# Will this change to a Trainium2 kernel pass its check?

The kernel runs 3 model parts in a row (loftr, wavlm, wan) on the 8 cores of one Trainium2 chip. It is written with Tile and Bass and kept as a source tree under src/, which a build step joins into one file. The check builds it, runs it in the instruction-level simulator with the race detector on, and compares the outputs with a reference. The source before the change passes.

## The change

~~~diff
--- a/src/common/fmnorm.py
+++ b/src/common/fmnorm.py
@@ -5,7 +5,7 @@
         Buf(f"{name}_xb", (P, kt, t), BF16, stage, stage),
         Buf(f"{name}_c", (P, kt, t), F32, stage, stage),
         Buf(f"{name}_sq", (P, kt, t), BF16, stage, stage),
-        Buf(f"{name}_r", (P, 2, t), F32, stage, stage),
+        Buf(f"{name}_r", (P, t), F32, stage, stage),
     ]
 def feature_sum(k, src, what):
     kt, t = src.shape[1], src.shape[2]
@@ -20,29 +20,33 @@
 def inv_root(k, out, total, n, eps):
     k.nc.scalar.activation(out=out, in_=total, func=ACT.Ln, scale=1.0 / n, bias=k.consts.scalar[eps])
     k.nc.scalar.activation(out=out, in_=out, func=ACT.Exp, scale=-0.5)
+def halves(kt):
+    return slice(0, kt // 2), slice(kt // 2, kt)
 def layernorm(k, name, x, out, eps, gain=None, bias=None, xb=None, wide=None, fill=()):
     nc, (kt, t) = k.nc, x.shape[1:]
     n = kt * P
     c, sq, r = (k.tile(f"{name}_{s}") for s in ("c", "sq", "r"))
     if xb is None:
         xb = k.tile(f"{name}_xb")[:]
-        nc.scalar.copy(out=xb, in_=x)
+        for s in halves(kt):
+            nc.scalar.copy(out=xb[:, s, :], in_=x[:, s, :])
     total = feature_sum(k, xb, "sum")
     for work in fill[:1]:
         work()
-    nc.vector.scalar_tensor_tensor(out=c[:], in0=across(total[:], kt), scalar=-1.0 / n, in1=x, op0=ALU.mult, op1=ALU.add)
-    nc.scalar.activation(out=sq[:], in_=c[:], func=ACT.Square)
+    for s in halves(kt):
+        nc.vector.scalar_tensor_tensor(out=c[:, s, :], in0=across(total[:], kt // 2), scalar=-1.0 / n, in1=x[:, s, :], op0=ALU.mult, op1=ALU.add)
+        nc.scalar.activation(out=sq[:, s, :], in_=c[:, s, :], func=ACT.Square)
     total = feature_sum(k, sq[:], "sqs")
     for work in fill[1:]:
         work()
-    inv_root(k, r[:, 0, :], total[:], n, eps)
+    inv_root(k, r[:], total[:], n, eps)
     if gain is None:
-        nc.vector.tensor_tensor(out=out, in0=c[:], in1=across(r[:, 0, :], kt), op=ALU.mult)
+        for s in halves(kt):
+            nc.vector.tensor_tensor(out=out[:, s, :], in0=c[:, s, :], in1=across(r[:], kt // 2), op=ALU.mult)
         return
-    nc.vector.tensor_tensor(out=c[:], in0=c[:], in1=across(r[:, 0, :], kt), op=ALU.mult)
-    first = out if wide is None else wide
     for i in range(kt):
-        nc.vector.tensor_scalar(out=first[:, i, :], in0=c[:, i, :], scalar1=gain[:, i : i + 1], scalar2=bias[:, i : i + 1], op0=ALU.mult, op1=ALU.add)
+        nc.vector.scalar_tensor_tensor(out=c[:, i, :], in0=c[:, i, :], scalar=gain[:, i : i + 1], in1=r[:], op0=ALU.mult, op1=ALU.mult)
+        nc.scalar.activation(out=out[:, i, :], in_=c[:, i, :], func=ACT.Identity, bias=bias[:, i : i + 1])
     if wide is not None:
-        nc.scalar.copy(out=out, in_=wide)
+        nc.gpsimd.tensor_tensor(out=wide, in0=c[:], in1=down(bias, t), op=ALU.add)
 
--- a/src/common/order.py
+++ b/src/common/order.py
@@ -1,8 +1,14 @@
 from src.common.kernel import F32, P
 def stage(k):
     k.tc.no_sync_barrier()
-def warm(k, n):
-    ps = k.spare.tile([P, 512], F32, "warm")
+def warm(k, n, behind=None):
+    rhs = k.consts.table if behind is None else behind
+    ps = k.spare.tile([P, rhs.shape[1]], F32, "warm")
     for _ in range(n):
-        k.nc.tensor.matmul(ps[:], k.consts.ones, k.consts.table, start=True, stop=True)
+        k.nc.tensor.matmul(ps[:], k.consts.ones[0 : rhs.shape[0], :], rhs, start=True, stop=True)
+def flat(tile, n=512):
+    view = tile[:]
+    if len(view.shape) == 3:
+        view = view.rearrange("p a b -> p (a b)")
+    return view[:, 0:n]
 
--- a/src/common/stream.py
+++ b/src/common/stream.py
@@ -9,7 +9,7 @@
     queue: str = "sync"
 def short(dst, src):
     n = src.shape[-1]
-    if len(src.shape) == 1 or n <= RUN:
+    if len(src.shape) < 3 or n <= RUN:
         return [(dst, src)]
     lead = (slice(None),) * (len(src.shape) - 1)
     return [(dst[(*lead, slice(a, min(a + RUN, n)))], src[(*lead, slice(a, min(a + RUN, n)))]) for a in range(0, n, RUN)]
--- a/src/common/tokenmlp.py
+++ b/src/common/tokenmlp.py
@@ -10,6 +10,13 @@
             for j, (lhsT, rhs) in enumerate(pairs):
                 k.mark = k.nc.tensor.matmul(ps[:, i, :], lhsT, rhs, start=j == 0, stop=j == len(pairs) - 1)
         done(a, ps)
+def adding(k, out, res):
+    def done(a, ps):
+        m = ps.shape[1]
+        for s in (slice(0, m // 2), slice(m // 2, m)):
+            to = slice(a + s.start, a + s.stop)
+            k.nc.vector.tensor_tensor(out=out[:, to, :], in0=ps[:, s, :], in1=res[:, to, :], op=ALU.add)
+    return done
 def cols(w, kt, n):
     return w[:, kt, n * P : (n + 1) * P]
 def gelu_into(k, pre, hid, bias):
--- a/src/loftr/plan.py
+++ b/src/loftr/plan.py
@@ -24,11 +24,11 @@
         Buf("l_p1", (P, TILES, T), BF16, "l.attn", "l.attn"),
         Buf("l_send", (WIDE, 8, OWN), BF16, "l.attn", "l.attn"),
         Buf("l_got", (WIDE, 8, OWN), BF16, "l.attn", "l.proj"),
-        Buf("l_wo", (WIDE, 8, KT * P), BF16, "l.attn", "l.proj"),
+        Buf("l_wo", (WIDE, 8, KT * P), BF16, "start", "l.proj"),
         Buf("l_x1", (P, KT, OWN), F32, "l.proj", "l.mlp"),
         Buf("l_h2", (P, KT, OWN), BF16, "l.proj", "l.mlp"),
         Buf("l_wup", (P, KT, HIDDEN), BF16, "start", "l.mlp"),
-        Buf("l_wdn", (P, HIDDEN // P, KT * P), BF16, "l.proj", "l.mlp"),
+        Buf("l_wdn", (P, HIDDEN // P, KT * P), BF16, "start", "l.mlp"),
         Buf("l_pre", (P, HIDDEN // P, OWN), F32, "l.mlp", "l.mlp"),
         Buf("l_hid", (P, HIDDEN // P, OWN), BF16, "l.mlp", "l.mlp"),
         Buf("l_y", (P, KT, HEAD), BF16, "l.mlp", "w.proj"),
@@ -43,10 +43,10 @@
     def rows(name):
         return lambda k, t: [(t[:], k.ins[name].rearrange("(kt p) c -> p kt c", p=P))]
     return [
-        *(Load(f"l_in{i}", x_rows(i), "scalar") for i in range(TILES)),
+        *(Load(f"l_in{i}", x_rows(i)) for i in range(TILES)),
         Load("l_wqkv", lambda k, t: headsplit.weight_pieces(k, t, D, *(k.ins[f"loftr_w_{c}"] for c in "qkv"))),
         Load("l_own", own_rows),
-        Load("l_wo", lambda k, t: headsplit.head_rows(t[0:D], k.ins["loftr_w_o"], D) + headsplit.half_rows(t[D:WIDE], k.ins["loftr_w_o"], D), "scalar"),
+        Load("l_wo", lambda k, t: headsplit.head_rows(t[0:D], k.ins["loftr_w_o"], D) + headsplit.half_rows(t[D:WIDE], k.ins["loftr_w_o"], D)),
         Load("l_wup", rows("loftr_w_mup")),
         Load("l_wdn", rows("loftr_w_mdown")),
     ]
--- a/src/loftr/tail.py
+++ b/src/loftr/tail.py
@@ -7,10 +7,7 @@
     got, wo, x1 = k.tile("l_got"), k.tile("l_wo"), k.tile("l_x1")
     def pairs(n):
         return ((wo[:, r, n * P : (n + 1) * P], got[:, r, :]) for r in range(8))
-    def done(a, ps):
-        span = slice(a, a + ps.shape[1])
-        k.nc.vector.tensor_tensor(out=x1[:, span, :], in0=ps[:], in1=k.tile("l_res")[:, span, :], op=ALU.add)
-    tokenmlp.project(k, pairs, KT, OWN, done)
+    tokenmlp.project(k, pairs, KT, OWN, tokenmlp.adding(k, x1, k.tile("l_res")))
     fmnorm.layernorm(k, "l_ln2", x1[:], k.tile("l_h2")[:], EPS, cols["g_m"], cols["b_m"], fill=fill)
 def mlp(k, cols):
     h, wup, wdn, hid = k.tile("l_h2"), k.tile("l_wup"), k.tile("l_wdn"), k.tile("l_hid")
--- a/src/schedule.py
+++ b/src/schedule.py
@@ -3,7 +3,7 @@
 from src.common.arena import Arena, Banks
 from src.common.exchange import Exchange
 from src.common.kernel import Kernel
-from src.common.order import stage, warm
+from src.common.order import flat, stage, warm
 from src.common.stream import Stream
 from src.loftr import attention as l_attention
 from src.loftr import norm as l_norm
@@ -49,14 +49,12 @@
     stage(k)
     l_attention.project(k, cols)
     stage(k)
-    k.stream.at("l.attn", k.mark)
     gate = l_attention.run(k)
     stage(k)
     k.stream.at("l.proj", gate)
-    warm(k, 14)
-    l_tail.project(k, cols, fill=[lambda: warm(k, 3), lambda: warm(k, 3)])
+    warm(k, 16, flat(k.tile("l_send")))
+    l_tail.project(k, cols, fill=[lambda: warm(k, 5), lambda: warm(k, 6)])
     stage(k)
-    k.stream.at("l.mlp", k.mark)
     l_tail.mlp(k, cols)
     k.gate = l_tail.hand_over(k)
 def wavlm(k):
@@ -68,27 +66,26 @@
     n_modulation.silu(k, k.n_cols)
     w_attention.bias_tiles(k)
     stage(k)
-    warm(k, 16)
+    warm(k, 20, flat(k.tile("l_y"), 384))
     w_attention.project(k, cols)
     stage(k)
-    k.stream.at("w.attn", k.mark)
     gate = w_attention.run(k)
     stage(k)
     k.stream.at("w.proj", gate)
     l_tail.output(k)
-    warm(k, 12)
-    w_tail.project(k, cols, fill=[lambda: warm(k, 3), lambda: n_modulation.make(k, k.n_cols, 0)])
+    n_modulation.make(k, k.n_cols, 0)
+    warm(k, 12, flat(k.tile("w_send")))
+    w_tail.project(k, cols, fill=[lambda: warm(k, 5), lambda: warm(k, 6)])
     stage(k)
-    k.stream.at("w.mlp", k.mark)
     w_tail.up(k, cols)
     stage(k)
     n_modulation.derive_first(k)
     n_weights.effective(k)
     w_tail.down_and_add(k)
     stage(k)
-    w_tail.norm(k, cols, fill=[lambda: warm(k, 3), lambda: n_weights.biases(k, k.n_cols)])
+    w_tail.norm(k, cols, fill=[lambda: warm(k, 5), lambda: n_weights.biases(k, k.n_cols)])
     stage(k)
-    k.gate = n_tail.first_norm(k, fill=[lambda: warm(k, 3), lambda: n_memory.turn(k)])
+    k.gate = n_tail.first_norm(k, fill=[lambda: warm(k, 5), lambda: n_memory.turn(k)])
 def wan(k):
     cols = k.n_cols
     stage(k)
@@ -112,19 +109,18 @@
     n_modulation.derive_others(k, cols)
     n_tail.residual(k)
     n_memory.scale(k)
-    warm(k, 12)
+    warm(k, 12, flat(k.tile("n_sendB")))
     stage(k)
     n_tail.project(k)
     stage(k)
-    k.stream.at("n.query", k.mark)
-    n_tail.queries(k, cols)
+    n_tail.queries(k, cols, fill=lambda: warm(k, 6))
     stage(k)
     n_cross.run(k)
     stage(k)
-    n_tail.output(k, cols, fill=[lambda: warm(k, 3), lambda: warm(k, 6)])
+    n_tail.output(k, cols, fill=[lambda: warm(k, 5), lambda: warm(k, 8)])
     stage(k)
     w_tail.store_output(k)
-    warm(k, 12)
+    warm(k, 16, flat(k.tile("n_h")))
     n_mlp.up(k, cols)
     stage(k)
     n_mlp.down_parts(k)
--- a/src/wan/mlp.py
+++ b/src/wan/mlp.py
@@ -36,6 +36,6 @@
             k.nc.tensor.matmul(ps[:], k.consts.eye, got[:, j, r], start=r == 0, stop=r == 7)
         k.nc.vector.tensor_tensor(out=t[:, span, :], in0=ps[:], in1=down(gate[:, span], OWN), op=ALU.mult)
         k.nc.vector.tensor_tensor(out=y[:, span, :], in0=t[:, span, :], in1=x2[:, span, :], op=ALU.add)
-    collect(k, "n", y[:])
-    store(k, "n", k.outs[2])
+        collect(k, f"n{j}", y[:, span, :])
+        store(k, f"n{j}", k.outs[2][:, j * PER * P : (j + 1) * PER * P])
 
--- a/src/wan/plan.py
+++ b/src/wan/plan.py
@@ -8,8 +8,8 @@
 QKV = 4 * D + WIDE
 def early():
     return [
-        Buf("n_wmod0", (P, KT, MODS[0] * P), BF16, "w.proj", "w.mlp"),
-        Buf("n_wmod1", (P, KT, MODS[1] * P), BF16, "n.qkv", "n.rope"),
+        Buf("n_wmod0", (P, KT, MODS[0] * P), BF16, "w.qkv", "w.mlp"),
+        Buf("n_wmod1", (P, KT, MODS[1] * P), BF16, "w.proj", "n.rope"),
         Buf("n_silu", (P, KT), BF16, "w.qkv", "n.rope"),
         Buf("n_modown0", (P, MODS[0]), F32, "w.proj", "w.mlp"),
         Buf("n_modown1", (P, MODS[1]), F32, "n.rope", "n.attn"),
@@ -17,10 +17,10 @@
         Buf("n_mod1", (P, 8, MODS[1]), F32, "n.rope", "n.out"),
         *(Buf(f"n_modx{i}", (P, KT), F32, "n.attn" if i else "w.proj", "n.out") for i in range(4)),
         Buf("n_shift", (P, KT), BF16, "w.proj", "n.qkv"),
-        Buf("n_mem", (P, KT * P), BF16, "w.mlp", "n.qkv"),
+        Buf("n_mem", (P, KT * P), BF16, "w.proj", "n.qkv"),
         Buf("n_memT", (P, KT, P), BF16, "w.norm", "n.qkv"),
-        Buf("n_wck", (P, KT, GROUP * D), BF16, "w.mlp", "n.qkv"),
-        Buf("n_wcv", (P, KT, GROUP * D), BF16, "w.mlp", "n.qkv"),
+        Buf("n_wck", (P, KT, GROUP * D), BF16, "w.proj", "n.qkv"),
+        Buf("n_wcv", (P, KT, GROUP * D), BF16, "w.proj", "n.qkv"),
         Buf("n_bcv", (1, GROUP * D), BF16, "start", "n.qkv"),
         Buf("n_bv", (1, WIDE), BF16, "start", "n.qkv"),
         Buf("n_bveff", (1, WIDE), BF16, "w.norm", "n.qkv"),
@@ -33,7 +33,7 @@
         Buf("n_ckr", (P, 2, P), F32, "n.proj", "n.proj"),
         Buf("n_ck", (P, 8, GROUP, P), BF16, "n.rope", "n.cross"),
         Buf("n_cv", (P, 8, GROUP * D), BF16, "n.rope", "n.cross"),
-        Buf("n_trig", (P, 2, TILES, D // 2), BF16, "w.mlp", "n.qkv"),
+        Buf("n_trig", (P, 2, TILES, D // 2), BF16, "w.proj", "n.qkv"),
         Buf("n_trig2", (P, 2, TILES, D // 2, 2), BF16, "n.qkv", "n.qkv"),
         Buf("n_cos", (P, T), BF16, "n.qkv", "n.rope"),
         Buf("n_sin", (P, T), BF16, "n.qkv", "n.rope"),
@@ -68,7 +68,7 @@
     pairs = HEADS // 2
     return [
         Buf("n_woA", (D, 8, F), BF16, "n.qkv", "n.proj"),
-        Buf("n_woB", (D // 2, 8, F), BF16, "n.rope", "n.proj"),
+        Buf("n_woB", (D // 2, 8, F), BF16, "n.qkv", "n.proj"),
         Buf("n_wcq", (P, KT, F), BF16, "n.rope", "n.proj"),
         Buf("n_wco", (P, KT, F), BF16, "n.proj", "n.co"),
         Buf("n_res", (P, KT, OWN), F32, "n.proj", "n.proj"),
@@ -86,14 +86,14 @@
         Buf("n_x2", (P, KT, OWN), F32, "n.co", "n.out"),
         Buf("n_h", (P, KT, OWN), BF16, "n.co", "n.up"),
         Buf("n_hT", (P, SENDS, 8, KT // SENDS, OWN), BF16, "n.co", "n.up"),
-        Buf("n_wup", (P, KT, UP), BF16, "n.query", "n.up"),
-        Buf("n_wdn", (P, len(UP_TILES), F), BF16, "n.query", "n.down"),
+        Buf("n_wup", (P, KT, UP), BF16, "n.proj", "n.up"),
+        Buf("n_wdn", (P, len(UP_TILES), F), BF16, "n.proj", "n.down"),
         Buf("n_hid", (P, len(UP_TILES), T), BF16, "n.up", "n.down"),
         Buf("n_part", (P, SENDS, 8, KT // SENDS, OWN), BF16, "n.down", "n.out"),
         Buf("n_parts", (P, SENDS, 8, KT // SENDS, OWN), BF16, "n.down", "n.out"),
         Buf("n_y", (P, KT, OWN), BF16, "n.out", "n.out"),
         Buf("n_ysum", (P, KT, OWN), F32, "n.out", "n.out"),
-    ] + fmnorm.plan("n_ln1", HALF, OWN, "w.norm") + fmnorm.plan("n_ln2", KT, OWN, "n.co") + collect.plan("n", OWN, KT, "n.out", "n.out")
+    ] + fmnorm.plan("n_ln1", HALF, OWN, "w.norm") + fmnorm.plan("n_ln2", KT, OWN, "n.co") + [b for i in range(SENDS) for b in collect.plan(f"n{i}", OWN, KT // SENDS, "n.out", "n.out")]
 def buffers():
     return early() + attention() + tail() + vectors.plan("n", 104, "start", "w.qkv", "n.out")
 def mod_slice(k, group):
@@ -102,7 +102,10 @@
 def mod_columns(k, tile, group):
     return [(tile[:], k.ins["wan_w_mod"][:, mod_slice(k, group)].rearrange("(kt p) c -> p kt c", p=P))]
 def first_loads():
-    return [Load("n_wmod0", lambda k, t: mod_columns(k, t, 0))]
+    return [
+        Load("n_wmod0", lambda k, t: mod_columns(k, t, 0)),
+        Load("n_wraw", lambda k, t: headsplit.weight_pieces(k, t, D, *(k.ins[f"wan_w_{c}"] for c in "qkv"))),
+    ]
 def loads():
     def rows(name):
         return lambda k, t: [(t[:], k.ins[name].rearrange("(kt p) c -> p kt c", p=P))]
@@ -111,14 +114,13 @@
     def down_rows(k, t):
         return [(t[0:n, i, :], k.ins["wan_w_down"][a : a + n, :]) for i, (a, n) in enumerate(UP_TILES)]
     return [
-        Load("n_wraw", lambda k, t: headsplit.weight_pieces(k, t, D, *(k.ins[f"wan_w_{c}"] for c in "qkv"))),
         Load("n_trig", trig),
         Load("n_mem", lambda k, t: [(t[:], k.ins["wan_mem"][:, :])]),
         Load("n_wck", rows("wan_w_ck")),
         Load("n_wcv", rows("wan_w_cv")),
         Load("n_wmod1", lambda k, t: mod_columns(k, t, 1)),
         Load("n_woA", lambda k, t: headsplit.head_rows(t[:], k.ins["wan_w_o"], D)),
-        Load("n_woB", lambda k, t: headsplit.half_rows(t[:], k.ins["wan_w_o"], D), "scalar"),
+        Load("n_woB", lambda k, t: headsplit.half_rows(t[:], k.ins["wan_w_o"], D)),
         Load("n_wcq", rows("wan_w_cq")),
         Load("n_wco", rows("wan_w_co")),
         Load("n_wup", rows("wan_w_up")),
--- a/src/wan/tail.py
+++ b/src/wan/tail.py
@@ -25,23 +25,22 @@
         k.nc.vector.tensor_tensor(out=x1[:, span, :], in0=x1[:, span, :], in1=res[:, span, :], op=ALU.add)
         k.nc.scalar.copy(out=k.tile("n_x1b")[:, span, :], in_=x1[:, span, :])
     tokenmlp.project(k, pairs, KT, OWN, done)
-def queries(k, cols):
+def queries(k, cols, fill):
     x, w, raw, sq, r, q = (k.tile(n) for n in ("n_x1b", "n_wcq", "n_cqraw", "n_cqsq", "n_cqr", "n_cq"))
     def done(a, ps):
         span = slice(a, a + ps.shape[1])
         k.nc.vector.tensor_tensor(out=raw[:, span, :], in0=ps[:], in1=down(cols["b_cq"][:, span], OWN), op=ALU.add)
         k.nc.scalar.activation(out=sq[:, span, :], in_=raw[:, span, :], func=ACT.Square)
     tokenmlp.project(k, lambda n: [(tokenmlp.cols(w, i, n), x[:, i, :]) for i in range(KT)], KT, OWN, done)
-    inv_root(k, r[:], feature_sum(k, sq[:], "cq")[:], F, EPS)
+    total = feature_sum(k, sq[:], "cq")
+    fill()
+    inv_root(k, r[:], total[:], F, EPS)
     k.nc.vector.scalar_tensor_tensor(out=raw[:], in0=raw[:], scalar=SCALE, in1=across(r[:], KT), op0=ALU.mult, op1=ALU.mult)
     k.nc.vector.tensor_tensor(out=q[:], in0=raw[:], in1=down(cols["g_cqn"], OWN), op=ALU.mult)
 def output(k, cols, fill=()):
     mix, w, x1, x2 = k.tile("n_cmix"), k.tile("n_wco"), k.tile("n_x1"), k.tile("n_x2")
     k.nc.gpsimd.tensor_tensor(out=x1[:], in0=x1[:], in1=down(cols["b_co"], OWN), op=ALU.add)
-    def done(a, ps):
-        span = slice(a, a + ps.shape[1])
-        k.nc.vector.tensor_tensor(out=x2[:, span, :], in0=ps[:], in1=x1[:, span, :], op=ALU.add)
-    tokenmlp.project(k, lambda n: [(tokenmlp.cols(w, i, n), mix[:, i, :]) for i in range(KT)], KT, OWN, done)
+    tokenmlp.project(k, lambda n: [(tokenmlp.cols(w, i, n), mix[:, i, :]) for i in range(KT)], KT, OWN, tokenmlp.adding(k, x2, x1))
     fmnorm.layernorm(k, "n_ln2", x2[:], k.tile("n_h")[:], EPS, derived(k, GAIN2), mod(k, SHIFT2), fill=fill)
     per, every, own = KT // SENDS, k.tile("n_hT"), k.tile("n_h")
     return k.exchange.together(*(gathering(every[:, i], own[:, i * per : (i + 1) * per, :], "R p k c -> S p R k c") for i in range(SENDS)))
--- a/src/wavlm/plan.py
+++ b/src/wavlm/plan.py
@@ -10,9 +10,9 @@
     b = [
         Buf("w_xT", (P, 8, KT, OWN), BF16, "l.mlp", "w.qkv"),
         Buf("w_xP", (P, KT, T), BF16, "w.qkv", "w.qkv"),
-        Buf("w_wqkv", (P, KT, 4 * D + WIDE), BF16, "l.proj", "w.qkv"),
+        Buf("w_wqkv", (P, KT, 4 * D + WIDE), BF16, "start", "w.qkv"),
         Buf("w_bv", (1, WIDE), BF16, "start", "w.qkv"),
-        Buf("w_hankel", (P, 2, 3 * P), BF16, "l.proj", "w.qkv"),
+        Buf("w_hankel", (P, 2, 3 * P), BF16, "start", "w.qkv"),
         Buf("w_bias", (P, 2, 2, BLOCK), BF16, "w.qkv", "w.attn"),
         Buf("w_q", (P, T), BF16, "w.qkv", "w.attn"),
         Buf("w_k", (P, T), BF16, "w.qkv", "w.attn"),
@@ -21,7 +21,7 @@
         Buf("w_p1", (P, BLOCK // P, T), BF16, "w.attn", "w.attn"),
         Buf("w_send", (WIDE, T), BF16, "w.attn", "w.attn"),
         Buf("w_got", (WIDE, 8, OWN), BF16, "w.attn", "w.proj"),
-        Buf("w_wo", (WIDE, 8, KT * P), BF16, "l.mlp", "w.proj"),
+        Buf("w_wo", (WIDE, 8, KT * P), BF16, "l.proj", "w.proj"),
         Buf("w_res", (P, KT, OWN), F32, "w.qkv", "w.proj"),
         Buf("w_x1", (P, KT, OWN), F32, "w.proj", "w.proj"),
         Buf("w_x2", (P, KT, OWN), F32, "w.proj", "w.mlp"),
@@ -32,9 +32,9 @@
         Buf("w_y", (P, KT, OWN), BF16, "w.norm", "n.proj"),
     ]
     for i in range(UP_PARTS):
-        b.append(Buf(f"w_wup{i}", (P, KT, HIDDEN // UP_PARTS), BF16, ("l.mlp", "w.qkv", "w.qkv")[i], "w.mlp"))
+        b.append(Buf(f"w_wup{i}", (P, KT, HIDDEN // UP_PARTS), BF16, ("l.proj", "l.proj", "w.qkv")[i], "w.mlp"))
     for i in range(DOWN_PARTS):
-        b.append(Buf(f"w_wdn{i}", (P, HIDDEN // P, KT * P // DOWN_PARTS), BF16, ("w.attn", "w.proj", "w.proj")[i], "w.mlp"))
+        b.append(Buf(f"w_wdn{i}", (P, HIDDEN // P, KT * P // DOWN_PARTS), BF16, ("w.qkv", "w.proj", "w.proj")[i], "w.mlp"))
     b += attend.plan("w", TILES, D, "w.attn") + softmax.plan("w", TILES, BLOCK, "w.attn", biased=True) + fmnorm.plan("w_ln1", KT, OWN, "w.proj")
     b += fmnorm.plan("w_ln2", KT, OWN, "w.norm") + collect.plan("w", OWN, KT, "n.proj", "n.up")
     return b + vectors.plan("w", 72, "start", "w.qkv", "w.mlp")
@@ -56,7 +56,7 @@
     out = [
         Load("w_wqkv", lambda k, t: headsplit.weight_pieces(k, t, D, *(k.ins[f"wavlm_w_{c}"] for c in "qkv"))),
         Load("w_hankel", hankel),
-        Load("w_wo", lambda k, t: headsplit.head_rows(t[0:D], k.ins["wavlm_w_o"], D) + headsplit.half_rows(t[D:WIDE], k.ins["wavlm_w_o"], D), "scalar"),
+        Load("w_wo", lambda k, t: headsplit.head_rows(t[0:D], k.ins["wavlm_w_o"], D) + headsplit.half_rows(t[D:WIDE], k.ins["wavlm_w_o"], D)),
     ]
     out += [Load(f"w_wup{i}", block("wavlm_w_up", i, UP_PARTS)) for i in range(UP_PARTS)]
     return out + [Load(f"w_wdn{i}", block("wavlm_w_down", i, DOWN_PARTS)) for i in range(DOWN_PARTS)]
--- a/src/wavlm/tail.py
+++ b/src/wavlm/tail.py
@@ -4,17 +4,12 @@
 from src.common.kernel import ALU, P
 from src.wavlm.config import EPS, HIDDEN, KT, OWN
 from src.wavlm.plan import DOWN_PARTS, UP_PARTS
-def added(k, out, res):
-    def done(a, ps):
-        span = slice(a, a + ps.shape[1])
-        k.nc.vector.tensor_tensor(out=out[:, span, :], in0=ps[:], in1=res[:, span, :], op=ALU.add)
-    return done
 def residual(k, cols):
     k.nc.vector.tensor_tensor(out=k.tile("w_res")[:], in0=k.tile("l_y")[:], in1=down(cols["b_o"], OWN), op=ALU.add)
 def project(k, cols, fill=()):
     got, wo, x1 = k.tile("w_got"), k.tile("w_wo"), k.tile("w_x1")
     pairs = lambda n: ((wo[:, r, n * P : (n + 1) * P], got[:, r, :]) for r in range(8))
-    tokenmlp.project(k, pairs, KT, OWN, added(k, x1, k.tile("w_res")))
+    tokenmlp.project(k, pairs, KT, OWN, tokenmlp.adding(k, x1, k.tile("w_res")))
     fmnorm.layernorm(k, "w_ln1", x1[:], k.tile("w_h")[:], EPS, cols["g_a"], cols["b_a"], wide=k.tile("w_x2")[:], fill=fill)
 def up(k, cols):
     h, x2 = k.tile("w_h"), k.tile("w_x2")
@@ -25,7 +20,7 @@
 def down_and_add(k):
     hid, downs, few = k.tile("w_hid"), [k.tile(f"w_wdn{i}") for i in range(DOWN_PARTS)], KT // DOWN_PARTS
     pairs = lambda n: ((tokenmlp.cols(downs[n // few], i, n % few), hid[:, i, :]) for i in range(HIDDEN // P))
-    tokenmlp.project(k, pairs, KT, OWN, added(k, k.tile("w_x3"), k.tile("w_x2")))
+    tokenmlp.project(k, pairs, KT, OWN, tokenmlp.adding(k, k.tile("w_x3"), k.tile("w_x2")))
 def norm(k, cols, fill=()):
     fmnorm.layernorm(k, "w_ln2", k.tile("w_x3")[:], k.tile("w_y")[:], EPS, cols["g_m"], cols["b_m"], fill=fill)
 def output(k):
~~~

## Review

The change alters tile lifetimes, load queues, stream gates, the fill matmuls and fmnorm. It drops the gates l.attn, l.mlp, w.attn, w.mlp and n.query. How does src/common/stream.py choose what to load at a gate, and in what queue and order?

~~~text
$ cat -n src/common/stream.py | sed -n '1,80p'
1	from dataclasses import dataclass
2	from concourse import mybir
3	DEPTH = 5
4	RUN = 256
5	@dataclass
6	class Load:
7	    name: str
8	    pieces: object
9	    queue: str = "sync"
10	def short(dst, src):
11	    n = src.shape[-1]
12	    if len(src.shape) == 1 or n <= RUN:
13	        return [(dst, src)]
14	    lead = (slice(None),) * (len(src.shape) - 1)
15	    return [(dst[(*lead, slice(a, min(a + RUN, n)))], src[(*lead, slice(a, min(a + RUN, n)))]) for a in range(0, n, RUN)]
16	class Stream:
17	    def __init__(self, k, loads):
18	        self.k, self.loads, self.count = k, loads, 0
19	        self.ring = [k.tc.alloc_semaphore(f"stream{i}") for i in range(DEPTH)]
20	    def at(self, stage, gate=None):
21	        for load in self.loads:
22	            if self.k.arena.bufs[load.name].born == stage:
23	                self.issue(load, gate)
24	                gate = None
25	    def small(self, name, pieces, queue="sync"):
26	        self.section(name, self.k.tile(name), pieces, self.k.tc.alloc_semaphore(name), None, queue)
27	    def issue(self, load, gate=None):
28	        tile = self.k.tile(load.name)
29	        self.section(load.name, tile, list(load.pieces(self.k, tile)), self.ring[self.count % DEPTH], gate, load.queue)
30	        self.count += 1
31	    def section(self, name, tile, pieces, sem, gate, queue):
32	        pieces = [cut for piece in pieces for cut in short(*piece)]
33	        with self.k.tc.tile_critical(name=f"load_{name}", done={(sem, 16 * len(pieces)): [tile[:]]}) as section:
34	            if gate is not None:
35	                info = mybir.DependencyInfo(mybir.DependencyClass.Sync, mybir.DependencyReason.DATA)
36	                self.k.tc.add_manual_dep(section, gate.ins.name, info, reason="queue policy")
37	            for dst, src in pieces:
38	                engine = "sync" if src.regs_read() else queue
39	                getattr(self.k.nc, engine).dma_start(out=dst, in_=src).then_inc(sem, 16)
~~~

The loads of a stage are issued in list order, the gate is handed to the first load alone, and each load signals ring semaphore count modulo 5. Hazards: warm reading l_send and w_send one stage after they die; ring counts. The final stage now collects and stores in parts with new names. What value does SENDS have?

~~~text
$ grep -rnE '^[A-Z_, 0-9]+ = ' src
src/main.py:2:ALL = ("core_a", "core_b", "hbm")
src/main.py:3:PAIR = ("core_a", "core_b")
src/wan/config.py:2:T, MEM, D, F, HIDDEN, HEADS = 512, 256, 128, 1536, 4480, 12
src/wan/config.py:3:KT, HALF, TILES, WIDE = F // P, F // P // 2, T // P, D + D // 2
src/wan/config.py:4:EPS, SCALE = 1e-6, 0.088388348
src/wan/config.py:5:OWN = T // CORES
src/wan/config.py:6:MODS = 2 * KT // CORES, 4 * KT // CORES
src/wan/config.py:7:UP = HIDDEN // CORES
src/wan/config.py:8:UP_TILES = [(a, min(P, UP - a)) for a in range(0, UP, P)]
src/wan/config.py:9:GROUP = 3
src/wan/config.py:10:SENDS = 3
src/wan/config.py:11:SHIFT1, SCALE1, GATE1, SHIFT2, SCALE2, GATE2 = range(6)
src/wan/mlp.py:7:PER = KT // SENDS
src/wan/plan.py:8:QKV = 4 * D + WIDE
src/wan/modulation.py:17:GAIN1, GAIN2, BIAS1, BIAS2 = range(4)
src/wavlm/config.py:2:T, D, F, HIDDEN, BLOCK = 512, 64, 768, 3072, 256
src/wavlm/config.py:3:KT, TILES, WIDE = F // P, T // P, D + D // 2
src/wavlm/config.py:4:EPS, SCALE = 1e-5, 0.125
src/wavlm/config.py:5:OWN = T // CORES
src/wavlm/config.py:6:BIAS_MID = 511
src/wavlm/plan.py:8:UP_PARTS, DOWN_PARTS = 3, 3
src/schedule.py:24:STAGES = ["first", "start", "l.norm", "l.qkv", "l.attn", "l.proj", "l.mlp", "w.qkv", "w.attn", "w.proj", "w.mlp", "w.norm"]
src/common/arena.py:4:BANKS, BANK_BYTES = 8, 2048
src/common/arena.py:5:SBUF_BYTES = 204 * 1024
src/common/arena.py:6:SIZES = {F32: 4, BF16: 2, mybir.dt.int32: 4}
src/common/stream.py:3:DEPTH = 5
src/common/stream.py:4:RUN = 256
src/common/consts.py:5:NAMES = ("eye", "tri", "flip", "swap")
src/common/consts.py:6:SCALARS = (1e-5, 1e-6)
src/common/headsplit.py:3:GROUP = 3
src/common/exchange.py:5:NODE = 128
src/common/exchange.py:6:ARMS = 2 * NODE
src/common/kernel.py:2:F32, BF16 = mybir.dt.float32, mybir.dt.bfloat16
src/common/kernel.py:3:ACT = mybir.ActivationFunctionType
src/common/kernel.py:4:ALU = mybir.AluOpType
src/common/kernel.py:5:AX = mybir.AxisListType
src/common/kernel.py:6:P = 128
src/common/kernel.py:7:CORES = 8
src/common/kernel.py:8:EVERY = [list(range(CORES))]
src/loftr/config.py:2:T, D, F, HIDDEN = 640, 64, 768, 1536
(49 lines in all)
~~~

SENDS is 3. l_send (l.attn) and w_send (w.attn) die before the warm that now reads them. More loads are now born at start against a ring of five. Where does the library treat tile_critical and its done counts?

~~~text
$ grep -rnE 'tile_critical|no_sync_barrier|done=|def add_manual_dep|alloc_semaphore' lib/concourse
(library or docs, not printed)
~~~

Which pages of docs/ describe the release of a tile whose bytes are reused, and a critical section's semaphore?

~~~text
$ grep -rnE 'tile_critical|released|overlap|no_sync_barrier' docs
(library or docs, not printed)
~~~

The greps pointed to docs/trainium-docs/programming-models/02-tile.md lines 36 to 140: line 48 treats tiles placed by offset, line 118 on treats critical sections. What does Tile add for overlapping offset tiles, and what does it refuse?

~~~text
$ cat -n docs/trainium-docs/programming-models/02-tile.md | sed -n '40,68p'
(library or docs, not printed)
~~~

Line 48 of that page says that the first write of a tile placed by offset waits until earlier-written tiles sharing its bytes have been used for the last time, and line 62 says that the compile stops with a deadlock where a single instruction has one tile as input and another tile, placed on those bytes, as output. A late reader of l_send or w_send thus blocks the first write of tiles placed on its bytes. The same grep pointed to lines 118 to 140 of that page for the critical section and done. What does a done count guarantee when several sections signal one semaphore, and how is their order kept?

~~~text
$ cat -n docs/trainium-docs/programming-models/02-tile.md | sed -n '112,191p'
(library or docs, not printed)
~~~

By line 157, a section's increment of a semaphore listed in done= is held back until the count of the section before it has been reached in full; line 174 excepts increments from other cores, and the loads make none. This closes the ring hazard. The next question is how the cross-core moves are ordered, since the collects stand on them. Which engine, semaphores and waits does src/common/exchange.py use?

~~~text
$ cat -n src/common/exchange.py | sed -n '1,80p'
1	from contextlib import contextmanager
2	from concourse import mybir
3	from concourse.libnrt import PhysicalAddress, get_dma_mask_from_physical, logical_to_physical_core_id
4	from src.common.kernel import CORES, EVERY
5	NODE = 128
6	ARMS = 2 * NODE
7	def gathering(dst, src, pattern):
8	    return dst, src, {"repeat": pattern}
9	def scattering(dst, src, pattern):
10	    return dst, src, {"rearrange": pattern}
11	class Round:
12	    def __init__(self, cc):
13	        self.cc, self.n = cc, 0
14	    def send(self, transfer):
15	        dst, src, pattern = transfer
16	        sem = self.cc.sems[self.n]
17	        self.n += 1
18	        inc = self.cc.remote_dma_broadcast_einops(dst, src, remote_sem=sem, **pattern)
19	        self.cc.wait_inc(sem, inc, acquire=[dst])
20	class Exchange:
21	    def __init__(self, k):
22	        self.k = k
23	    @contextmanager
24	    def round(self, dsts, bulk=False):
25	        stream = "bulk" if bulk else None
26	        with self.k.tc.collective(replica_groups=EVERY, shared_outs=list(dsts), sems=len(dsts), stream=stream) as cc:
27	            yield Round(cc)
28	    def together(self, *transfers, bulk=False):
29	        with self.round([t[0] for t in transfers], bulk) as r:
30	            for t in transfers:
31	                r.send(t)
32	        return r.cc.last_trigger
33	    def gather(self, dst, src, pattern, bulk=False):
34	        return self.together(gathering(dst, src, pattern), bulk=bulk)
35	    def scatter(self, dst, src, pattern):
36	        return self.together(scattering(dst, src, pattern))
37	    def to_zero(self, dst, src, stream="zero"):
38	        with self.k.tc.collective(replica_groups=EVERY, shared_outs=[dst], sems=1, stream=stream) as cc:
39	            for arm in self.k.tc.SwitchCoreId([mybir.EngineType.Pool], n=ARMS):
40	                rank = arm.logical % CORES
41	                first = arm.logical - rank
42	                there, mask = self._route(first, rank, arm.node_id_4)
43	                if rank:
44	                    cc.remote_dma(dst[:, rank - 1], src, remote_sem=cc.sems[0], pid=there.pnc, routing_id=there.rid, dma_engine_mask=mask)
45	                else:
46	                    cc.wait_entry_barrier(synchronizes=[dst])
47	                    total = sum(self._route(first, r, arm.node_id_4)[1].bit_count() for r in range(1, CORES))
48	                    cc.wait_inc(cc.sems[0], total, acquire=[dst])
49	    def _route(self, first, rank, node):
50	        here, there = (logical_to_physical_core_id(core, node) for core in (first + rank, first))
51	        return PhysicalAddress.from_phys(there, node_id=node), get_dma_mask_from_physical(here, there)
~~~

The new hazard: three zero-stream rounds now follow back to back with one semaphore each, and rank 0 alone calls wait_entry_barrier. Where does lib decide a collective's semaphores, stream and entry barrier?

~~~text
$ grep -rnE 'entry_barrier|def collective|stream=|_stream|parity|def wait_inc' lib/concourse/tile.py
(library or docs, not printed)
~~~

Line 2266 of tile.py was pointed to. What does collective in tile.py promise between rounds of one stream?

~~~text
$ cat -n lib/concourse/tile.py | sed -n '2264,2343p'
(library or docs, not printed)
~~~

The docstring from line 2337 goes on. What must hold before a slot of the ring, now taken by two more rounds, is used again?

~~~text
$ cat -n lib/concourse/tile.py | sed -n '2337,2416p'
(library or docs, not printed)
~~~

Lines 2363 to 2367 of tile.py ask for alternate_barrier_sems where a body does not tie all cores; src/common/exchange.py line 38 leaves it off, and to_zero sends to core 0 alone. The next question is which rounds precede the last ones and on which stream. Which lines of src/ call together, gather, scatter, collect or to_zero?

~~~text
$ grep -rnE 'together\(|\.gather\(|scatter\(|collect\(k|to_zero|sem_count|manual_schedule|exchange\b' src
src/wan/tail.py:2:from src.common.exchange import gathering
src/wan/tail.py:10:    return k.exchange.gather(k.tile("n_nT")[:], k.tile("n_n")[:], "R p k c -> S p R k c")
src/wan/tail.py:47:    return k.exchange.together(*(gathering(every[:, i], own[:, i * per : (i + 1) * per, :], "R p k c -> S p R k c") for i in range(SENDS)))
src/wan/mlp.py:2:from src.common.exchange import scattering
src/wan/mlp.py:19:    with k.exchange.round([got[:, j] for j in range(SENDS)]) as r:
src/wan/mlp.py:39:    collect(k, "n", y[:])
src/wan/memory.py:2:from src.common.exchange import gathering
src/wan/memory.py:37:    return k.exchange.together(
src/wan/attention.py:2:from src.common.exchange import scattering
src/wan/attention.py:21:    trigger = k.exchange.gather(k.tile("n_sumall")[:], sums[:], "R p i c -> S (R p) i c")
src/wan/attention.py:43:    return k.exchange.together(*(scattering(k.tile(f"n_got{s}")[:], k.tile(f"n_send{s}")[:], "R p (S c) -> S p R c") for s in "AB"))
src/wan/modulation.py:13:    k.exchange.gather(k.tile(f"n_mod{group}")[:], own[:], "R p c -> S p R c", bulk=True)
src/wavlm/tail.py:32:    collect(k, "w", k.tile("w_y")[:])
src/wavlm/attention.py:34:    return k.exchange.scatter(got[:], send[:], "R p (S c) -> S p R c")
src/schedule.py:4:from src.common.exchange import Exchange
src/schedule.py:32:        k.stream, k.exchange = Stream(k, l_plan.loads() + n_plan.first_loads() + w_plan.loads() + n_plan.loads()), Exchange(k)
src/common/collect.py:7:def collect(k, name, y, stream="zero"):
src/common/collect.py:15:    k.exchange.to_zero(others[:], rows[:], stream)
src/common/exchange.py:28:    def together(self, *transfers, bulk=False):
src/common/exchange.py:34:        return self.together(gathering(dst, src, pattern), bulk=bulk)
src/common/exchange.py:35:    def scatter(self, dst, src, pattern):
src/common/exchange.py:36:        return self.together(scattering(dst, src, pattern))
src/common/exchange.py:37:    def to_zero(self, dst, src, stream="zero"):
src/common/kernel.py:15:        self.arena = self.banks = self.spare = self.stream = self.exchange = self.consts = None
src/loftr/tail.py:30:    return k.exchange.gather(k.tile("w_xT")[:], k.tile("l_y")[:], "R p k c -> S p R k c")
src/loftr/tail.py:34:    collect(k, "l", every[:])
src/loftr/attention.py:41:    return k.exchange.scatter(got[:], send[:], "R p S c -> S p R c")
~~~

The last stage decides whether another exchange ties the cores between the collects. What stands in src/wan/mlp.py between the scatter round, each sum and the collect, and where would the three new rounds fall?

~~~text
$ cat -n src/wan/mlp.py | sed -n '1,42p'
1	from src.common.collect import collect, store
2	from src.common.exchange import scattering
3	from src.common.fmnorm import down
4	from src.common.kernel import ACT, ALU, F32, P
5	from src.wan.config import GATE2, KT, OWN, SENDS, UP_TILES
6	from src.wan.modulation import BIAS2, derived, mod
7	PER = KT // SENDS
8	def up(k, cols):
9	    h, w, hid = k.tile("n_hT"), k.tile("n_wup"), k.tile("n_hid")
10	    ps = [k.banks.tile([n, 8, OWN], F32, "up") for _, n in UP_TILES]
11	    for i in range(KT):
12	        for t, (a, n) in enumerate(UP_TILES):
13	            k.nc.tensor.matmul(ps[t][:], w[:, i, a : a + n], h[:, i // PER, :, i % PER, :], start=i == 0, stop=i == KT - 1)
14	    for t, (a, n) in enumerate(UP_TILES):
15	        bias = cols["b_up"][0:n, t : t + 1]
16	        k.nc.scalar.activation(out=hid[0:n, t, :], in_=ps[t][:].rearrange("p r c -> p (r c)"), func=ACT.Gelu_apprx_tanh, bias=bias)
17	def down_parts(k):
18	    w, hid, part, got = k.tile("n_wdn"), k.tile("n_hid"), k.tile("n_part"), k.tile("n_parts")
19	    with k.exchange.round([got[:, j] for j in range(SENDS)]) as r:
20	        for c in range(KT):
21	            ps = k.banks.tile([P, 8, OWN], F32, "down")
22	            for i, (_, n) in enumerate(UP_TILES):
23	                out = ps[:].rearrange("p s c -> p (s c)")
24	                k.nc.tensor.matmul(out, w[0:n, i, c * P : (c + 1) * P], hid[0:n, i, :], start=i == 0, stop=i == len(UP_TILES) - 1)
25	            evacuate = k.nc.scalar.copy if c % 2 else k.nc.vector.tensor_copy
26	            evacuate(out=part[:, c // PER, :, c % PER, :], in_=ps[:])
27	            if c % PER == PER - 1:
28	                r.send(scattering(got[:, c // PER], part[:, c // PER], "R p S n c -> S p R n c"))
29	def finish(k):
30	    got, x2, y, gate, t = k.tile("n_parts"), k.tile("n_x2"), k.tile("n_y"), mod(k, GATE2), k.tile("n_ysum")
31	    k.nc.gpsimd.tensor_tensor(out=x2[:], in0=x2[:], in1=down(derived(k, BIAS2), OWN), op=ALU.add)
32	    for j in range(SENDS):
33	        span = slice(j * PER, (j + 1) * PER)
34	        ps = k.banks.tile([P, PER, OWN], F32, "sum")
35	        for r in range(8):
36	            k.nc.tensor.matmul(ps[:], k.consts.eye, got[:, j, r], start=r == 0, stop=r == 7)
37	        k.nc.vector.tensor_tensor(out=t[:, span, :], in0=ps[:], in1=down(gate[:, span], OWN), op=ALU.mult)
38	        k.nc.vector.tensor_tensor(out=y[:, span, :], in0=t[:, span, :], in1=x2[:, span, :], op=ALU.add)
39	    collect(k, "n", y[:])
40	    store(k, "n", k.outs[2])
~~~

The printed finish loop holds no other exchange between j rounds, so three zero-stream rounds follow one another. Open: whether the build refuses it, and exact offsets. Does the check report a barrier semaphore race?

## Verdict

1. src/wan/mlp.py line 39 held one collect after the loop. The change puts one in each of SENDS = 3 passes, on stream "zero" with different tiles.
2. src/common/exchange.py line 38 opens each round without alternate_barrier_sems, and lines 43 to 48 send from ranks 1 to 7 to rank 0 alone. The docstring in tile.py, lines 2363 to 2367, asks for that flag where transfers do not tie every core to every other, or a signal can count for an earlier barrier.
3. Before, the exchanges at src/wan/tail.py line 47 and src/wan/mlp.py line 19 stood between the w round and the n round. Now the loop holds nothing of that kind between n0, n1 and n2: a fast core can signal the n1 barrier while another still waits in n0. This risk weighs most and likely comes out as a semaphore race. Whether the build refuses it was not read.
4. Ring of loads: 02-tile.md line 157 orders a core's own increments of a semaphore listed in done=, closed.
5. l_send and w_send are read one stage late. Line 48 of the page makes new tiles wait for the late reader, so likely only a delay. Exact offsets stay open.

Forecast: semaphore race.

## The check

~~~text
tile_stack_loftr_wavlm_wan.py: 37 modules, 1422 lines
E   concourse.bass_interp.WorkerRaceCondition: Worker process crashed during simulation: 1 (exit code 1), 2 (exit code 1), 3 (exit code 1), 4 (exit code 1), 5 (exit code 1), 6 (exit code 1), 7 (exit code 1), 8 (exit code 1)
E   Worker 1 raised bass_rust.SemaphoreRace: core 1 (I-4239) increments semaphore 254:monotonic_254 from 48 to 50 and is ordered neither after Pool (I-3934)'s wait for it >= 48 nor after core 0 (I-3927) (incremented it to 34), core 7 (I-3927) (incremented it to 36), core 1 (I-3927) (incremented it to 38), core 4 (I-3927) (incremented it to 40), core 3 (I-3927) (incremented it to 42), core 2 (I-3927) (incremented it to 44), core 6 (I-3927) (incremented it to 46), core 5 (I-3927) (incremented it to 48), which that wait counted: on hardware it may land first and be what that wait saw instead.
E   (The other workers' errors are in this exception's `raised`, and on stderr.)
1 failed
~~~

## Finding the cause

The check reports a semaphore race on 254:monotonic_254: an increment from 48 to 50 against a wait for 48 filled by eight increments of 2. This is likely the counted barrier of the zero stream. Which code in lib uses alternate_barrier_sems?

~~~text
$ grep -rnE 'alternate_barrier_sems|def _barrier_keys|def _collective_token|alternat' lib/concourse/tile.py
(library or docs, not printed)
~~~

Another cure is a stream of its own for each part. Which lines of src/ set a stream name, so that each name's rounds can be listed?

~~~text
$ grep -rnE 'stream ?=|stream\)|"zero"|bulk=' src
src/wan/memory.py:41:        bulk=True,
src/wan/modulation.py:13:    k.exchange.gather(k.tile(f"n_mod{group}")[:], own[:], "R p c -> S p R c", bulk=True)
src/common/collect.py:7:def collect(k, name, y, stream="zero"):
src/common/collect.py:15:    k.exchange.to_zero(others[:], rows[:], stream)
src/common/exchange.py:24:    def round(self, dsts, bulk=False):
src/common/exchange.py:25:        stream = "bulk" if bulk else None
src/common/exchange.py:26:        with self.k.tc.collective(replica_groups=EVERY, shared_outs=list(dsts), sems=len(dsts), stream=stream) as cc:
src/common/exchange.py:28:    def together(self, *transfers, bulk=False):
src/common/exchange.py:33:    def gather(self, dst, src, pattern, bulk=False):
src/common/exchange.py:34:        return self.together(gathering(dst, src, pattern), bulk=bulk)
src/common/exchange.py:37:    def to_zero(self, dst, src, stream="zero"):
src/common/exchange.py:38:        with self.k.tc.collective(replica_groups=EVERY, shared_outs=[dst], sems=1, stream=stream) as cc:
src/common/kernel.py:15:        self.arena = self.banks = self.spare = self.stream = self.exchange = self.consts = None
~~~

The message names instructions I-4239, I-3927 and I-3934 of the barrier. Which further errors does check.log hold for them?

~~~text
$ grep -rnE 'I-4239|I-3927|I-3934|mlp.py|collect.py|exchange.py|Error|Race' check.log
30:bass_rust.SemaphoreRace: Pool (I-3932) waits for semaphore $254 monotonic_254 >= 48, which can be met by core 0 (I-3927) (incremented it to 34), core 7 (I-3927) (incremented it to 36), core 1 (I-3927) (incremented it to 38), core 4 (I-3927) (incremented it to 40), core 3 (I-3927) (incremented it to 42), core 2 (I-39
44:bass_rust.SemaphoreRace: Pool (I-3930) waits for semaphore $254 monotonic_254 >= 48, which can be met by core 0 (I-3927) (incremented it to 34), core 7 (I-3927) (incremented it to 36), core 1 (I-3927) (incremented it to 38), core 6 (I-3927) (incremented it to 40), core 4 (I-3927) (incremented it to 42), core 3 (I-39
58:bass_rust.SemaphoreRace: Pool (I-3938) waits for semaphore $254 monotonic_254 >= 48, which can be met by core 3 (I-3927) (incremented it to 34), core 0 (I-3927) (incremented it to 36), core 7 (I-3927) (incremented it to 38), core 1 (I-3927) (incremented it to 40), core 4 (I-3927) (incremented it to 42), core 2 (I-39
74:bass_rust.SemaphoreRace: core 1 (I-4239) increments semaphore 254:monotonic_254 from 48 to 50 and is ordered neither after Pool (I-3934)'s wait for it >= 48 nor after core 0 (I-3927) (incremented it to 34), core 7 (I-3927) (incremented it to 36), core 1 (I-3927) (incremented it to 38), core 4 (I-3927) (incremented i
90:bass_rust.SemaphoreRace: core 2 (I-4239) increments semaphore 254:monotonic_254 from 50 to 52 and is ordered neither after Pool (I-3936)'s wait for it >= 48 nor after core 0 (I-3927) (incremented it to 34), core 1 (I-3927) (incremented it to 36), core 7 (I-3927) (incremented it to 38), core 4 (I-3927) (incremented i
104:bass_rust.SemaphoreRace: Pool (I-3931) waits for semaphore $254 monotonic_254 >= 48, which can be met by core 0 (I-3927) (incremented it to 34), core 7 (I-3927) (incremented it to 36), core 1 (I-3927) (incremented it to 38), core 4 (I-3927) (incremented it to 40), core 3 (I-3927) (incremented it to 42), core 2 (I-3
120:bass_rust.SemaphoreRace: core 1 (I-4239) increments semaphore 254:monotonic_254 from 50 to 52 and is ordered neither after Pool (I-3937)'s wait for it >= 48 nor after core 0 (I-3927) (incremented it to 34), core 7 (I-3927) (incremented it to 36), core 1 (I-3927) (incremented it to 38), core 2 (I-3927) (incremented 
136:bass_rust.SemaphoreRace: core 1 (I-4239) increments semaphore 254:monotonic_254 from 50 to 52 and is ordered neither after Pool (I-3933)'s wait for it >= 48 nor after core 0 (I-3927) (incremented it to 34), core 7 (I-3927) (incremented it to 36), core 1 (I-3927) (incremented it to 38), core 4 (I-3927) (incremented 
150:E   concourse.bass_interp.WorkerRaceCondition: Worker process crashed during simulation: 1 (exit code 1), 2 (exit code 1), 3 (exit code 1), 4 (exit code 1), 5 (exit code 1), 6 (exit code 1), 7 (exit code 1), 8 (exit code 1)
[cut]
~~~

In the lines printed, check.log holds eight such reports on monotonic_254: four name a signal I-4239 of core 1 or 2 against a Pool wait for 48, four say that a Pool wait for 48 can be met by I-3927 increments and are cut off there. The grep of src/ lists streams zero, bulk and the unnamed one; the grep of tile.py pointed to lines 1857 and 1978. What barrier set does a new stream name get?

~~~text
$ cat -n lib/concourse/tile.py | sed -n '1853,1925p'
(library or docs, not printed)
~~~

The second place that grep pointed to is the token at line 1978.

~~~text
$ cat -n lib/concourse/tile.py | sed -n '1978,2025p'
(library or docs, not printed)
~~~

Lines 1853 to 1892 key the barrier semaphores by replica groups and stream, with one semaphore per barrier step where neither alternate_barrier_sems nor an entry is passed. Where does bass.py allocate them?

~~~text
$ grep -rnE '_get_or_alloc_barrier_monotonic_sems|def _monotonic_semaphore_at|def .*monotonic|monotonic.*(free|left|id)' lib/concourse/bass.py
(library or docs, not printed)
~~~

The grep pointed in bass.py to lines 1708 to 1774. Can a further barrier set be allocated after the ordinary semaphores of the load ring?

~~~text
$ cat -n lib/concourse/bass.py | sed -n '1670,1745p'
(library or docs, not printed)
~~~

The signal sides of the alternate sets are also open. How do lines 2416 on in tile.py order the signals of a round after the previous round's wait?

~~~text
$ cat -n lib/concourse/tile.py | sed -n '2416,2490p'
(library or docs, not printed)
~~~

By the comment at lines 2422 to 2424, a round's ready signal waits for arrivals announced earlier on two sets of slots, those that the round takes and those of the collective before it with the same key; arrivals which that collective settled are left out. The docstring, lines 2337 to 2342, says that barrier semaphores are allocated on first use, and that a further stream name on unchanged groups adds one set of them, or two with alternate_barrier_sems. Is the race gone when n0, n1 and n2 each take their own zero stream?

The message names monotonic_254, likely the barrier semaphore of the stream "zero". I-3927 of the eight cores raises it by 2 each, from 32 to 48, and the Pool waits for 48 read it. I-4239 of core 1, likely the ready signal of round n1, raises it to 50 and nothing orders it behind the waits of other cores. In round n0, to_zero (src/common/exchange.py lines 38 to 48) sends to rank 0 alone, so a sender that has passed its own barrier can signal n1 while another core still waits and lacks a signal. The change set this off in finish of src/wan/mlp.py with collect(k, f"n{j}", y[:, span, :]) in the loop: three rounds in a row on the default stream of collect, with no exchange between them that ties all cores.

~~~diff
--- a/src/wan/mlp.py
+++ b/src/wan/mlp.py
@@ -36,6 +36,6 @@
             k.nc.tensor.matmul(ps[:], k.consts.eye, got[:, j, r], start=r == 0, stop=r == 7)
         k.nc.vector.tensor_tensor(out=t[:, span, :], in0=ps[:], in1=down(gate[:, span], OWN), op=ALU.mult)
         k.nc.vector.tensor_tensor(out=y[:, span, :], in0=t[:, span, :], in1=x2[:, span, :], op=ALU.add)
-        collect(k, f"n{j}", y[:, span, :])
+        collect(k, f"n{j}", y[:, span, :], f"zero{j}")
         store(k, f"n{j}", k.outs[2][:, j * PER * P : (j + 1) * PER * P])
 
~~~

The build likely finds three more barrier semaphores, and the race on the zero barrier should be gone, since each new stream has a single round and no later signal can meet its wait. The check likely passes; the read of l_send and w_send one stage late is the remaining open point.

~~~text
tile_stack_loftr_wavlm_wan.py: 37 modules, 1422 lines
Relative error of output 0 in the simulator: 2.915e-03
Relative error of output 1 in the simulator: 8.237e-03
Relative error of output 2 in the simulator: 7.901e-03
1 passed
~~~

## Why

The changed finish in src/wan/mlp.py calls collect inside its loop, so rounds n0, n1 and n2 followed one another on stream "zero". The run stopped with SemaphoreRace on monotonic_254: I-4239 of core 1, likely the ready signal of n1, raised it from 48 to 50, ordered neither after Pool's wait for 48 nor after the eight increments which that wait counted. The sole edit gave each part its own stream, f"zero{j}", and the check passed, which bears out the shared stream as the cause. No run isolates the part played by to_zero sending to rank 0 alone.

In these runs, to_zero rounds back to back on one stream raced, while rounds on one stream with exchanges among all cores traced between them held, as did back-to-back rounds each on its own stream.

Read before the verdict: src/common/stream.py:1-80, docs/trainium-docs/programming-models/02-tile.md:40-68, docs/trainium-docs/programming-models/02-tile.md:112-191, src/common/exchange.py:1-80, lib/concourse/tile.py:2264-2343, lib/concourse/tile.py:2337-2416, src/wan/mlp.py:1-42.
